# Will this change to a Trainium2 kernel pass its check?

The kernel runs 3 model parts in a row (falcon, hunyuan, whisper) on the 8 cores of one Trainium2 chip. It is written with Tile and Bass and kept as a source tree under src/, which a build step joins into one file. The check builds it, runs it in the instruction-level simulator with the race detector on, and compares the outputs with a reference. The source before the change passes.

## The change

~~~diff
--- a/src/falcon/norm1.py
+++ b/src/falcon/norm1.py
@@ -6,13 +6,13 @@
         self.env = env
         self.xt = [span.take(D * 2) for _ in range(5)]
         self.xn = [span.take(D * 2) for _ in range(2)]
-        self.st = [span.sub(512) for _ in range(2)]
+        self.st = [span.sub(512) for _ in range(3)]
     def fetch(self, i):
         x = self.env.tile("f_xt", [128, D], BF, self.xt[i % len(self.xt)])
         self.env.nc.sync.dma_start(out=x[:], in_=self.env.ins["falcon_x"][128 * i:128 * i + 128, :])
         return x
     def factors(self, xs, turn):
-        env, nc, n, span = self.env, self.env.nc, len(xs), self.st[turn % 2].again()
+        env, nc, n, span = self.env, self.env.nc, len(xs), self.st[turn % 3].again()
         stats = env.tile("f_n1_st", [128, n, 4, 6], F32, span)
         mv = env.tile("f_n1_mv", [128, n, 2], F32, span)
         inv, shift = (env.tile(name, [128, n], F32, span) for name in ("f_n1_inv", "f_n1_shift"))
--- a/src/falcon/norm2.py
+++ b/src/falcon/norm2.py
@@ -19,9 +19,8 @@
         inv_sqrt(env, self.inv[:], self.mv[:, 1:2], EPS, self.small, "f_n2")
         for n in range(4):
             c = slice(512 * n, 512 * n + 512)
-            nc.vector.tensor_scalar(self.h[:, c], self.x1[:, c], self.mv[:, 0:1], self.inv[:], ALU.subtract, ALU.mult)
-            nc.vector.tensor_tensor(self.h[:, c], self.h[:, c], self.gain[:, c], ALU.mult)
-            nc.vector.tensor_tensor(self.h[:, c], self.h[:, c], self.bias[:, c], ALU.add)
+            nc.vector.scalar_tensor_tensor(self.h[:, c], self.x1[:, c], self.mv[:, 0:1], self.gain[:, c], ALU.subtract, ALU.mult)
+            nc.vector.scalar_tensor_tensor(self.h[:, c], self.h[:, c], self.inv[:], self.bias[:, c], ALU.mult, ALU.add)
     def send(self, piece, everyone, span, bank):
         env = self.env
         mine = env.tile("f_h2t", [128, KD, PIECE], BF, span)
--- a/src/falcon/stages.py
+++ b/src/falcon/stages.py
@@ -32,11 +32,14 @@
         env.stream.pump("f_wv1")
         xs += [n1.fetch(i) for i in range(2, 5)]
         h_at = [span.take(KD * 256 * 2) for _ in range(2)]
-        hs = []
+        hs, rows = [], []
+        def statistics(g):
+            i0, n = GROUPS[g]
+            rows.append(n1.factors(xs[i0:i0 + n], g))
         def turn(g):
             i0, n = GROUPS[g]
+            inv, shift = rows[g]
             hs.append(env.tile("f_h", [128, KD, 128 * n], BF, h_at[g % 2]))
-            inv, shift = n1.factors(xs[i0:i0 + n], g)
             for i in range(i0, i0 + n):
                 j = slice(i - i0, i - i0 + 1)
                 n1.run(i, xs[i], inv[:, j], shift[:, j], hs[g], 128 * (i - i0), (0, 1))
@@ -45,6 +48,7 @@
                 elif i + 5 == TILES:
                     env.stream.pump()
         with env.tc.manual_schedule(engines={ENG.DVE}):
+            statistics(0)
             cols = self.cols = raw.turn(plan.small, 7)
             self.cols_tile = raw.tile
             fold = Fold(env, cols, bv, plan.small)
@@ -52,13 +56,16 @@
             turn(0)
             fold.query_key(0, parts[0], 7)
             fold.query_key(1, parts[1], 7)
+            statistics(1)
             for g, (i0, n) in enumerate(GROUPS):
                 part = hs[g], 128 * i0, 128 * n
                 qkv.query_key(env, plan, fold, *part, (2, 3, 4, 5))
+                if g == 0:
+                    fold.value(parts[2], 7)
+                if g + 2 < len(GROUPS):
+                    statistics(g + 2)
                 if g + 1 < len(GROUPS):
                     turn(g + 1)
-                if g == 0:
-                    fold.value(parts[2], 7)
                 last = qkv.value(env, plan, fold, *part, (6, 7))
                 if g == 1:
                     position_rows(env, plan, span.sub(15 * 1024), last)
@@ -101,7 +108,7 @@
         mix.project(env, self.all_mix, self.b_o, self.norm, (0, 1, 2, 3))
         env.stream.side(loads[KD // 4 - 1], plan.rest.start + 75008)
         self.norm.finish()
-        env.fill(3.0)
+        env.fill(2.5)
     def send(self):
         env = self.env
         span = self.plan.rest.again()
@@ -119,7 +126,7 @@
         env.stream.hold(self.alls[3][:])
         env.stream.side(self.last_down, self.plan.rest.start + 62464)
         env.stream.pump()
-        env.fill(8.0)
+        env.fill(6.0)
     def up(self, between):
         env = self.env
         for q, (hid, first) in enumerate(((self.hid_x, 0), (self.hid_x, 256), (self.hid_y, 0), (self.hid_b, 0))):
~~~

## Review

The change adds a third statistics slot, reorders statistics ahead of turns, fuses the second norm into two scalar_tensor_tensor operations and shortens two fills. How does src/falcon/stages.py place the memory and order the work?

~~~text
$ cat -n src/falcon/stages.py | sed -n '1,80p'
1	from src.common.arena import Span
2	from src.common.order import merge, run
3	from src.common.owners import BLOCKS, rows_in_order
4	from src.common.types import BF, ENG, F32
5	from src.common.vectors import Columns, row, spread
6	from src.falcon import ffn, mix, qkv
7	from src.falcon.alibi import constant_rows, position_rows
8	from src.falcon.attend import Attend
9	from src.falcon.config import D, E, HEADS, KD, MH, PIECE, T, TILES
10	from src.falcon.fold import Fold
11	from src.falcon.norm1 import Norm1
12	from src.falcon.norm2 import Norm2
13	from src.falcon.plan import Plan, ffn_loads as plan_loads
14	from src.falcon.scores import RowMax
15	from src.sbuf_map import ATT, SMALL
16	GROUPS = ((0, 1), (1, 1), (2, 2), (4, 2), (6, 2))
17	class Falcon:
18	    def __init__(self, env, sbuf_map):
19	        work = sbuf_map.work.again()
20	        self.env, self.plan = env, Plan(env, work.sub(SMALL, "falcon small"), work.sub(ATT, "falcon att"), work.sub(work.left, "falcon rest"))
21	    def projections(self):
22	        env, plan, ins = self.env, self.plan, self.env.ins
23	        span = plan.rest.again()
24	        n1 = Norm1(env, span)
25	        vec = [(n, ins[f"falcon_{n}"], 128) for n in ("g_a", "b_a", "b_q", "b_k", "b_up")]
26	        raw = Columns(env, "f_vec", vec, span, env.stream.first)
27	        bv = row(env, "f_bv", ins["falcon_b_v"], plan.small)
28	        constant_rows(env, plan)
29	        xs = [n1.fetch(0)]
30	        env.stream.pump("f_wk1")
31	        xs.append(n1.fetch(1))
32	        env.stream.pump("f_wv1")
33	        xs += [n1.fetch(i) for i in range(2, 5)]
34	        h_at = [span.take(KD * 256 * 2) for _ in range(2)]
35	        hs = []
36	        def turn(g):
37	            i0, n = GROUPS[g]
38	            hs.append(env.tile("f_h", [128, KD, 128 * n], BF, h_at[g % 2]))
39	            inv, shift = n1.factors(xs[i0:i0 + n], g)
40	            for i in range(i0, i0 + n):
41	                j = slice(i - i0, i - i0 + 1)
42	                n1.run(i, xs[i], inv[:, j], shift[:, j], hs[g], 128 * (i - i0), (0, 1))
43	                if i + 5 < TILES:
44	                    xs.append(n1.fetch(i + 5))
45	                elif i + 5 == TILES:
46	                    env.stream.pump()
47	        with env.tc.manual_schedule(engines={ENG.DVE}):
48	            cols = self.cols = raw.turn(plan.small, 7)
49	            self.cols_tile = raw.tile
50	            fold = Fold(env, cols, bv, plan.small)
51	            parts = [[env.stream.take(f"f_w{w}{part}") for part in range(2)] for w in "qkv"]
52	            turn(0)
53	            fold.query_key(0, parts[0], 7)
54	            fold.query_key(1, parts[1], 7)
55	            for g, (i0, n) in enumerate(GROUPS):
56	                part = hs[g], 128 * i0, 128 * n
57	                qkv.query_key(env, plan, fold, *part, (2, 3, 4, 5))
58	                if g + 1 < len(GROUPS):
59	                    turn(g + 1)
60	                if g == 0:
61	                    fold.value(parts[2], 7)
62	                last = qkv.value(env, plan, fold, *part, (6, 7))
63	                if g == 1:
64	                    position_rows(env, plan, span.sub(15 * 1024), last)
65	        env.stream.done(*[f"f_w{w}{part}" for part in range(2) for w in "qkv"])
66	    def attention(self, before_mix):
67	        env, plan, ins = self.env, self.plan, self.env.ins
68	        span = plan.rest.again()
69	        self.all_mix = env.tile("f_all_mix", [128, 2, 8, 128], BF, span)
70	        mixes = [env.tile("f_mix", [128, 8, 128], BF, span) for _ in range(2)]
71	        top, att = RowMax(env, plan, span), Attend(env, plan, span)
72	        self.own = env.tile("f_own", [128, D], BF, span)
73	        mix.fetch_own(env, ins["falcon_x"], self.own)
74	        self.gain, self.bias = spread(env, "f_gm", ins["falcon_g_m"], 128, span), spread(env, "f_bm", ins["falcon_b_m"], 128, span)
75	        self.b_o = row(env, "f_bo", ins["falcon_b_o"], plan.small)
76	        self.b_down = row(env, "f_bdn", ins["falcon_b_down"], plan.small)
77	        before_mix(Span(plan.rest.start + 48 * 1024, plan.rest.end - plan.rest.start - 48 * 1024))
78	        def close(head):
79	            run(att.pending)
80	            if head % 2:
~~~

Lines 24 to 64 showed the order: statistics reads xs entries that turn appends, fold.value shares bank 7 with the other folds, and span.sub(15 * 1024) is taken after h_at. Open hazards: overlap or overflow in the span from the extra 512 bytes, slot reuse of statistics, and DVE order. How does Norm1 allocate and use its slots?

~~~text
$ cat -n src/falcon/norm1.py | sed -n '1,60p'
1	from src.common.norms import inv_sqrt
2	from src.common.types import ACTF, ALU, BF, F32
3	from src.falcon.config import D, EPS, KD
4	class Norm1:
5	    def __init__(self, env, span):
6	        self.env = env
7	        self.xt = [span.take(D * 2) for _ in range(5)]
8	        self.xn = [span.take(D * 2) for _ in range(2)]
9	        self.st = [span.sub(512) for _ in range(2)]
10	    def fetch(self, i):
11	        x = self.env.tile("f_xt", [128, D], BF, self.xt[i % len(self.xt)])
12	        self.env.nc.sync.dma_start(out=x[:], in_=self.env.ins["falcon_x"][128 * i:128 * i + 128, :])
13	        return x
14	    def factors(self, xs, turn):
15	        env, nc, n, span = self.env, self.env.nc, len(xs), self.st[turn % 2].again()
16	        stats = env.tile("f_n1_st", [128, n, 4, 6], F32, span)
17	        mv = env.tile("f_n1_mv", [128, n, 2], F32, span)
18	        inv, shift = (env.tile(name, [128, n], F32, span) for name in ("f_n1_inv", "f_n1_shift"))
19	        for j, x in enumerate(xs):
20	            for c in range(4):
21	                nc.vector.bn_stats(stats[:, j, c, :], x[:, 512 * c:512 * c + 512])
22	            nc.vector.bn_aggr(mv[:, j, :], stats[:, j, :, :])
23	        inv_sqrt(env, inv[:], mv[:, :, 1], EPS, span, "f_n1")
24	        nc.vector.scalar_tensor_tensor(shift[:], mv[:, :, 0], -1.0, inv[:], ALU.mult, ALU.mult)
25	        return inv, shift
26	    def run(self, i, x, inv, shift, h, at, banks):
27	        env, nc = self.env, self.env.nc
28	        xn = env.tile("f_xn", [128, D], BF, self.xn[i % 2])
29	        nc.scalar.activation(xn[:], x[:], ACTF.Identity, bias=shift, scale=inv)
30	        for half in range(2):
31	            ps = env.bank("f_n1_ps", [128, 8, 128], BF, banks[half])
32	            for j in range(8):
33	                k = 8 * half + j
34	                nc.tensor.transpose(ps[:, j, :], xn[:, 128 * k:128 * k + 128], env.consts.ident[:])
35	            nc.scalar.copy(h[:, 8 * half:8 * half + 8, at:at + 128], ps[:])
~~~

The printed Norm1.factors calls inv_sqrt with the statistics span itself, so scratch lies in the slot too. What does inv_sqrt in src/common/norms.py allocate, and on which engines does it run?

~~~text
$ cat -n src/common/norms.py | sed -n '1,50p'
1	from contextlib import nullcontext
2	from concourse import mybir
3	from src.common.types import ALU, AX, BF, F32
4	def inv_sqrt(env, out, in_, eps, span, name):
5	    nc, shape = env.nc, list(in_.shape)
6	    v, half, a = (env.tile(name + n, shape, F32, span) for n in ("_v", "_h", "_a"))
7	    nc.vector.tensor_scalar_add(v[:], in_, eps)
8	    bits = a[:].bitcast(mybir.dt.int32)
9	    nc.vector.tensor_scalar(bits, v[:].bitcast(mybir.dt.int32), 1, None, ALU.logical_shift_right)
10	    nc.vector.tensor_scalar(half[:], in_, eps, -0.5, ALU.add, ALU.mult)
11	    nc.vector.tensor_scalar(out.bitcast(mybir.dt.int32), bits, -1.0, float(0x5F3759DF), ALU.mult, ALU.add)
12	    for _ in range(3):
13	        if shape[1] == 1:
14	            nc.vector.scalar_tensor_tensor(a[:], out, half[:], out, ALU.mult, ALU.mult)
15	        else:
16	            nc.vector.tensor_tensor(a[:], out, out, ALU.mult)
17	            nc.vector.tensor_tensor(a[:], a[:], half[:], ALU.mult)
18	        nc.vector.scalar_tensor_tensor(out, a[:], 1.5, out, ALU.add, ALU.mult)
19	def row_stats(env, x, eps, span, name):
20	    nc, (p, width) = env.nc, x.shape
21	    parts = next(n for n in range(-(-width // 512), 9) if width % n == 0)
22	    step = width // parts
23	    stats = env.tile(name + "_st", [p, parts, 6], F32, span)
24	    mv = env.tile(name + "_mv", [p, 2], F32, span)
25	    for c in range(parts):
26	        nc.vector.bn_stats(stats[:, c, :], x[:, c * step:(c + 1) * step])
27	    nc.vector.bn_aggr(mv[:], stats[:])
28	    inv = env.tile(name + "_inv", [p, 1], F32, span)
29	    inv_sqrt(env, inv[:], mv[:, 1:2], eps, span, name)
30	    return mv[:, 0:1], inv[:]
31	def normalize(env, out, x, mean, inv):
32	    env.nc.vector.tensor_scalar(out, x, mean, inv, ALU.subtract, ALU.mult)
33	def head_norm(env, out, xs, heads, width, eps, span, name):
34	    nc, p, every = env.nc, xs[0].shape[0], heads * len(xs)
35	    sq = env.tile(name + "_sq", [p, every, width], F32, span)
36	    total, inv = (env.tile(name + n, [p, every], F32, span) for n in ("_sum", "_inv"))
37	    views = [x.rearrange("p (h e) -> p h e", h=heads) for x in xs]
38	    for j, x in enumerate(views):
39	        nc.scalar.square(sq[:, heads * j:heads * j + heads, :], x)
40	    nc.vector.reduce_sum(total[:], sq[:], axis=AX.X)
41	    inv_sqrt(env, inv[:], total[:], width * eps, span, name)
42	    for j, x in enumerate(views):
43	        h = slice(heads * j, heads * j + heads)
44	        nc.vector.tensor_tensor(out[:, h, :], x, inv[:, h].unsqueeze(2).broadcast_to([p, heads, width]), ALU.mult)
45	def norm_turn(env, out, x, eps, scale, shift, span, name, banks, fill=0.0, opened=nullcontext):
46	    nc, (n, d) = env.nc, x.shape
47	    mean, inv = row_stats(env, x, eps, span, name)
48	    xn = env.tile(name + "_xn", [n, d], BF, span)
49	    normalize(env, xn[:], x, mean, inv)
50	    env.fill(fill)
~~~

Norm1 slots hold 192 + 32 + 32 + 32 + 3 * 32 = 384 of 512 bytes for two tiles, so a slot does not overflow. The shift of 512 bytes in rest is open, as are the statistics reuse and both fills. Where in src are rest, raw offsets and map sizes written down?

~~~text
$ grep -rnE 'rest|1024|ATT|SMALL|\.start \+|def fill|manual_schedule' src
src/hunyuan/stages.py:19:        self.small = keep.sub(1024)
src/hunyuan/stages.py:33:        span = temp.sub(6 * 1024)
src/hunyuan/stages.py:138:        temp = span.sub(15 * 1024)
src/hunyuan/stages.py:162:        env, nc, span = self.env, self.env.nc, Span(self.map.qkv.start + 8448, 6144)
src/hunyuan/stages.py:163:        temp = Span(self.map.cross.start + 12288, 6144)
src/hunyuan/stages.py:166:        self.x_more = env.tile("h_x_more", [MORE, D], F32, self.map.late_x.start + D * 6)
src/hunyuan/config.py:7:MEM, MEM_D = 256, 1024
src/hunyuan/config.py:13:BLOCKS3 = ((0, 512), (512, 512), (1024, 384))
src/sbuf_map.py:4:CONST, RING, HAND, KEEP = 2560, 57 * 1024, 5632, 27 * 1024
src/sbuf_map.py:5:SMALL, ATT = 10 * 1024, 25088
src/sbuf_map.py:15:        w, rest = work.start, work.start + SMALL + ATT
src/sbuf_map.py:16:        assert ATT == HALL + X1
src/sbuf_map.py:20:        self.hall = at(w + SMALL, HALL, "h of all tokens")
src/sbuf_map.py:21:        self.late_x = at(rest, 16384, "x1, xb and rows")
src/sbuf_map.py:22:        p0 = rest + 16384
src/sbuf_map.py:32:        self.audio = at(w, SMALL + HALL - 2560, "cross keys and values")
src/sbuf_map.py:33:        self.audio_w = at(w + SMALL + HALL, 8192, "w_ck"), at(work.end - 8192, 8192, "w_cv")
src/sbuf_map.py:34:        self.frames_t = self.audio.end, self.qkv.start + 11008
src/whisper/stages.py:16:        env, ins, temp = self.env, self.env.ins, Span(self.map.hand.start + 4096, 1536)
src/schedule.py:21:    with pools[0] as sbuf, pools[1] as psum, tc.manual_schedule(engines={ENG.SP, ENG.PE, ENG.Pool}):
src/schedule.py:50:    x_at = sbuf_map.hand.start + D * 2
src/common/turn.py:9:    nc, per = env.nc, 1024 // rows
src/common/order.py:22:    def fill(self, us):
src/common/env.py:6:    def fill(self, us):
src/common/softmax.py:11:        nc.tensor.matmul(ps[0:at + 2, i, :], pad[:, tiles.start + i, 0:at + 2], env.consts.ident[0:p, 0:p], start=True, stop=True)
src/common/softmax.py:18:        steps = [(w, values(j)) for j, w in weights(tiles.start + i)]
src/common/norms.py:51:    per = 1024 // n
src/falcon/stages.py:15:from src.sbuf_map import ATT, SMALL
src/falcon/stages.py:20:        self.env, self.plan = env, Plan(env, work.sub(SMALL, "falcon small"), work.sub(ATT, "falcon att"), work.sub(work.left, "falcon rest"))
src/falcon/stages.py:23:        span = plan.rest.again()
src/falcon/stages.py:47:        with env.tc.manual_schedule(engines={ENG.DVE}):
src/falcon/stages.py:64:                    position_rows(env, plan, span.sub(15 * 1024), last)
src/falcon/stages.py:68:        span = plan.rest.again()
src/falcon/stages.py:77:        before_mix(Span(plan.rest.start + 48 * 1024, plan.rest.end - plan.rest.start - 48 * 1024))
src/falcon/stages.py:100:        self.norm = Norm2(env, self.own, self.x1, self.gain, self.bias, plan.small, plan.rest.start + 4096)
src/falcon/stages.py:102:        env.stream.side(loads[KD // 4 - 1], plan.rest.start + 75008)
src/falcon/stages.py:107:        span = self.plan.rest.again()
src/falcon/stages.py:113:        mine = Span(self.plan.rest.start + 70912, 4096)
src/falcon/stages.py:120:        env.stream.side(self.last_down, self.plan.rest.start + 62464)
src/falcon/config.py:1:T, D, HID = 1024, 2048, 8192
(46 lines in all)
~~~

The two shortened fills stand in the rest of src/falcon/stages.py, which is not printed yet. What surrounds env.fill(3.0) and env.fill(8.0)?

~~~text
$ cat -n src/falcon/stages.py | sed -n '77,150p'
77	        before_mix(Span(plan.rest.start + 48 * 1024, plan.rest.end - plan.rest.start - 48 * 1024))
78	        def close(head):
79	            run(att.pending)
80	            if head % 2:
81	                pair = head // 2
82	                with env.exchange.open(self.all_mix[:, pair, :, :]) as ex:
83	                    att.turn(rows[pair], mixes[pair][:], 7)
84	                    ex.all_to_all(mixes[pair][:])
85	        rows = [env.tile("f_rows", [128, TILES, 2 * E], BF, at) for at in att.rows_at]
86	        run(top.run(0, (0, 1, 2)))
87	        for head in range(HEADS):
88	            top.rows(head, 7)
89	            if head:
90	                close(head - 1)
91	            following = top.run(head + 1, (0, 1, 2)) if head + 1 < HEADS else iter(())
92	            merge(att.head(head, rows[head // 2], (3, 4), (5, 6)), following, 2)
93	        close(HEADS - 1)
94	        env.stream.hold(self.all_mix[:, 1, :, :])
95	    def output(self):
96	        env, plan = self.env, self.plan
97	        self.x1 = env.tile("f_x1", [128, D], F32, plan.att.end - D * 4)
98	        loads = plan_loads(env.ins)
99	        self.last_down = loads[-1]
100	        self.norm = Norm2(env, self.own, self.x1, self.gain, self.bias, plan.small, plan.rest.start + 4096)
101	        mix.project(env, self.all_mix, self.b_o, self.norm, (0, 1, 2, 3))
102	        env.stream.side(loads[KD // 4 - 1], plan.rest.start + 75008)
103	        self.norm.finish()
104	        env.fill(3.0)
105	    def send(self):
106	        env = self.env
107	        span = self.plan.rest.again()
108	        self.hid_x = env.tile("f_hidx", [128, MH, 512], BF, span)
109	        self.hid_y = env.tile("f_hidy", [128, MH, 256], BF, span)
110	        self.hid_b = env.tile("f_hidb", [128, MH, 256], BF, span)
111	        self.slots = span.again_from()
112	        self.alls = [env.tile("f_h2all", [128, 8, KD, PIECE], BF, span) for _ in range(4)]
113	        mine = Span(self.plan.rest.start + 70912, 4096)
114	        self.norm.send(0, self.alls[0], mine, 4)
115	        env.stream.hold(self.alls[0][:])
116	        env.stream.done(*[f"f_wo1{r}" for r in range(8)], last=f"f_wup{KD - 8}")
117	        for q in range(1, 4):
118	            self.norm.send(q, self.alls[q], mine, 4 + q % 2)
119	        env.stream.hold(self.alls[3][:])
120	        env.stream.side(self.last_down, self.plan.rest.start + 62464)
121	        env.stream.pump()
122	        env.fill(8.0)
123	    def up(self, between):
124	        env = self.env
125	        for q, (hid, first) in enumerate(((self.hid_x, 0), (self.hid_x, 256), (self.hid_y, 0), (self.hid_b, 0))):
126	            between.get(q, lambda: None)()
127	            ffn.up(env, (self.cols_tile, self.cols["b_up"]), self.alls[q], hid, first, (0, 1, 2, 3))
128	        env.stream.done(*[f"f_wup{k}" for k in range(0, KD - 4, 4)])
129	    def down_first(self, hand_over):
130	        env = self.env
131	        self.y = env.tile("f_y", [128, D], BF, hand_over)
132	        at = [self.slots.take(ffn.SLOT) for _ in range(ffn.SENDS + ffn.RECVS)]
133	        self.down = ffn.Down(env, self.b_down, self.x1, self.y, self.hid_x, self.hid_y, self.hid_b, at[:ffn.SENDS], at[ffn.SENDS:])
134	        first = self.down.first((0, 1, 2, 3), (4, 5))
135	        self.later = self.down.later((6, 7), (6, 7))
136	        env.filler.add(self.later.products())
137	        run(first)
138	    def sum_columns(self):
139	        self.env.stream.done(*[f"f_wdn{m}" for m in range(0, MH - 2, 2)])
140	        run(self.later.sums(slice(0, 2)))
141	    def close(self):
142	        env = self.env
143	        yield from self.later.sums(slice(2, 4))
144	        self.every = env.nc.dram_tensor("falcon_every", [8, 128, D], BF, addr_space="Shared")
145	        env.exchange.gather(self.every[:, :, :], self.y[:], "R p f -> S R p f", "late")
146	    def store(self):
147	        for block in BLOCKS:
148	            dst, src = rows_in_order(self.every, *block, D)(self.env.outs[0])
149	            self.env.nc.sync.dma_start(out=dst, in_=src)
~~~

Projections need 28672 + 3 * 512 + raw + 16384 + 15360 bytes of rest at most; src/schedule.py line 21 fixes SP, PE and Pool by program order. The fills are unresolved. What do fill and behind do in src/common/order.py?

~~~text
$ cat -n src/common/order.py | sed -n '1,80p'
1	from collections import deque
2	from concourse import mybir
3	from src.common.types import F32
4	WARM_US, WARM_BANK = 0.133, 7
5	def run(gen):
6	    for _ in gen:
7	        pass
8	def merge(main, other, ahead=0):
9	    gens = [other] * ahead + [main]
10	    for g in gens:
11	        next(g, None)
12	    live = [main, other]
13	    while live:
14	        for g in list(live):
15	            if next(g, live) is live:
16	                live.remove(g)
17	class Fill:
18	    def __init__(self, env):
19	        self.env, self.queue = env, deque()
20	    def add(self, gen):
21	        self.queue.append(gen)
22	    def fill(self, us):
23	        while self.queue and us > 0:
24	            took = next(self.queue[0], None)
25	            if took is None:
26	                self.queue.popleft()
27	            else:
28	                us -= took
29	        self.warm(us)
30	    def warm(self, us):
31	        n = int(us / WARM_US)
32	        if n > 0:
33	            ps, zeros = self.env.bank("warm_ps", [128, 256], F32, WARM_BANK), self.env.consts.idle
34	            for _ in range(n):
35	                self.env.nc.tensor.matmul(ps[:], zeros[:, 0:128], zeros, start=True, stop=True)
36	    def finish(self, count=None):
37	        for _ in range(len(self.queue) if count is None else count):
38	            run(self.queue.popleft())
39	def behind(env, inst, other):
40	    env.tc.add_manual_dep(getattr(inst, "ins", inst), other.ins.name, mybir.DependencyInfo(mybir.DependencyClass.Sync, mybir.DependencyReason.DATA), reason="order")
41	def pe_us(columns, matmuls=0):
42	    return columns / 1950.0 + 0.003 * matmuls
~~~

The manual schedule of SP, PE and Pool stands in src/schedule.py line 21, with other layers beside falcon. In which order are projections, attention, output and send emitted?

~~~text
$ cat -n src/schedule.py | sed -n '1,80p'
1	from src.common.arena import Arena
2	from src.common.consts import Consts
3	from src.common.env import Env
4	from src.common.evac import Evac
5	from src.common.exchange import Exchange
6	from src.common.order import Fill
7	from src.common.pipeline import Pipeline
8	from src.common.stream import Stream
9	from src.common.types import BF, ENG
10	from src.falcon import plan as falcon_plan
11	from src.falcon.stages import Falcon
12	from src.hunyuan import plan as hunyuan_plan
13	from src.hunyuan.config import D, OWN
14	from src.hunyuan.stages import Hunyuan
15	from src.sbuf_map import SbufMap
16	from src.whisper import plan as whisper_plan
17	from src.whisper.config import D as WD, T as WT
18	from src.whisper.stages import Whisper
19	def run(tc, ins, outs):
20	    pools = tc.sbuf_pool(name="sbuf", bufs=1), tc.psum_pool(name="psum", bufs=1)
21	    with pools[0] as sbuf, pools[1] as psum, tc.manual_schedule(engines={ENG.SP, ENG.PE, ENG.Pool}):
22	        env, sbuf_map = Env(tc, ins, outs, Arena(sbuf, psum)), SbufMap()
23	        env.consts = Consts(env, sbuf_map.const)
24	        env.exchange, env.evac, env.filler = Exchange(env), Evac(env), Fill(env)
25	        env.stream, env.pipeline = Stream(env, sbuf_map.ring), Pipeline(env)
26	        ffn = falcon_plan.ffn_loads(ins)
27	        env.stream.plan(falcon_plan.qkv_loads(ins) + falcon_plan.out_loads(ins) + ffn[:3] + ffn[4:-1])
28	        env.stream.plan(hunyuan_plan.loads(ins) + whisper_plan.loads(ins))
29	        layers(env, sbuf_map)
30	def layers(env, sbuf_map):
31	    falcon, hunyuan, whisper = Falcon(env, sbuf_map), Hunyuan(env, sbuf_map), Whisper(env, sbuf_map)
32	    falcon.projections()
33	    falcon.attention(hunyuan.fetch)
34	    env.filler.add(hunyuan.before(sbuf_map.hall.again(), (6, 7)))
35	    falcon.output()
36	    falcon.send()
37	    def send_before():
38	        env.filler.finish()
39	        hunyuan.send_before()
40	    falcon.up({1: send_before, 3: lambda: hunyuan.modulation(6)})
41	    falcon.down_first(sbuf_map.hand.again())
42	    whisper.fetch_vectors()
43	    hunyuan.attention_input(falcon.y[0:OWN, 0:D])
44	    env.filler.finish()
45	    hunyuan.projections(falcon.sum_columns)
46	    env.filler.add(falcon.close())
47	    hunyuan.attention(whisper)
48	    hunyuan.cross_attention()
49	    hunyuan.norm3()
50	    x_at = sbuf_map.hand.start + D * 2
51	    x = env.tile("w_x", [WT, WD], BF, x_at)
52	    hunyuan.feed_next(x[:])
53	    env.fill(4.0)
54	    def close():
55	        env.filler.finish()
56	        hunyuan.store()
57	    whisper.run(x, x_at, falcon.store, close)
~~~

Fill.fill pulls generator steps of hunyuan.before until the microseconds are used, so the shorter fills move real work, not only warming; send_before finishes the queue. src/schedule.py line 34 adds hunyuan.before on hall with banks 6 and 7 before output and send. What does it read and write, step by step, in src/hunyuan/stages.py?

~~~text
$ cat -n src/hunyuan/stages.py | sed -n '14,84p'
14	from src.hunyuan.self_attn import SelfAttention
15	class Hunyuan:
16	    def __init__(self, env, sbuf_map):
17	        self.env, self.map = env, sbuf_map
18	        keep = sbuf_map.keep.again()
19	        self.small = keep.sub(1024)
20	        self.keep = keep.sub(keep.left)
21	    def fetch(self, temp):
22	        env, ins = self.env, self.env.ins
23	        w_mod, w_ckv = plan.loads_before(ins)
24	        env.stream.side(w_ckv, temp)
25	        self.text = cross_kv.inputs(env, temp)
26	        self.cond = modulate.inputs(env, temp)
27	        self.w_up0 = plan.up_loads(ins)[0]
28	        self.vec = (Columns(env, "h_gain", [(n, ins[f"hunyuan_g_{n}"], E) for n in ("qn", "kn", "cqn", "ckn")], self.small),
29	                    Columns(env, "h_bup", [("b", ins["hunyuan_b_up"], 128)], self.small))
30	        env.stream.side(w_mod, self.keep.start)
31	    def before(self, temp, banks):
32	        env, keep = self.env, self.keep
33	        span = temp.sub(6 * 1024)
34	        temp = temp.sub(temp.left)
35	        self.k_all = env.tile("h_k_all", [128, 8, MINE, MEM], BF, keep)
36	        self.v_all = env.tile("h_v_all", [128, 8, 2, MINE, V_W], BF, keep)
37	        g = self.vec[0].turn(self.small, banks[0])
38	        for n in g:
39	            env.nc.vector.tensor_scalar_mul(g[n], g[n], ROOT * (SCALE if "q" in n else 1.0))
40	        self.gain = {n: v[0:E, :] for n, v in g.items()}
41	        self.b_up = self.vec[1].turn(self.small, banks[1])["b"]
42	        yield 0.1
43	        silu = modulate.condition(env, self.cond[0], span, banks[0])
44	        self.finish_kv = yield from cross_kv.run(env, *self.text, self.gain["ckn"], self.k_all, self.v_all, temp, banks)
45	        every = yield from modulate.compute(env, silu, self.cond[1], span, banks)
46	        self.mod_at = every, keep.sub(keep.left), span
47	    def send_before(self):
48	        every, span, temp = self.mod_at
49	        raw, self.gates = modulate.fetch(self.env, every, span, temp)
50	        self.finish_kv()
51	        self.mod_at = raw, span
52	    def modulation(self, bank):
53	        self.mod = modulate.columns(self.env, *self.mod_at, bank)
54	    def attention_input(self, x):
55	        env, ins, temp = self.env, self.env.ins, self.map.tail.again()
56	        self.x = x
57	        self.rows = rows_of(env, "h_bqkv", [ins[f"hunyuan_b_{n}"] for n in "qkv"], temp), row(env, "h_bo", ins["hunyuan_b_o"], temp)
58	        mine = env.tile("h_ht", [128, KD, OWN], BF, temp)
59	        self.h = env.tile("h_hall", [128, KD, T], BF, self.map.hall.start)
60	        @contextmanager
61	        def opened():
62	            with env.exchange.open(self.h[:].rearrange("p k (r t) -> p k r t", t=OWN)) as ex:
63	                yield lambda: ex.gather(mine[:], "R p k t -> S p k R t")
64	        norm_turn(env, mine, x, EPS, self.mod[1], self.mod[0], temp, "h_n1", (0, 1), 6.0, opened)
65	        env.stream.hold(self.h[:])
66	    def projections(self, between):
67	        env, nc, span = self.env, self.env.nc, self.map.qkv.again()
68	        q, k = (env.tile(n, [128, MINE, T], BF, span) for n in ("h_q", "h_k"))
69	        v = env.tile("h_v", [128, TILES, MINE, V_W], BF, span)
70	        self.mix = env.tile("h_mix", [OWN, 8, MINE, E], BF, span)
71	        nc.gpsimd.memset(q[64:128, :, :], 0.0)
72	        nc.gpsimd.memset(k[64:128, :, :], 0.0)
73	        nc.gpsimd.memset(k[M_ROW:M_ROW + 2, :, :], 1.0)
74	        nc.gpsimd.memset(v[:, :, :, E:V_W], 1.0)
75	        project = qkv.Project(env, self.h, self.rows[0], (self.gain["qn"], self.gain["kn"]), q, k, v, self.map.exps)
76	        ps = project.multiply(0, (0, 1, 2, 3), 4)
77	        for pair in range(qkv.PAIRS):
78	            n = project.norm(pair, ps)
79	            if pair + 1 < qkv.PAIRS:
80	                ps = project.multiply(pair + 1, (0, 1, 2, 3), 4)
81	            else:
82	                env.stream.done("h_wqkv")
83	                env.fill(3.0)
84	            if pair == 0:
~~~

The steps of hunyuan.before read text, cond and w_ckv in the span from rest + 49152, where sends also place tiles. Which step reads which input, and what microseconds does each yield, in cross_kv.py?

~~~text
$ cat -n src/hunyuan/cross_kv.py | sed -n '1,60p'
1	from src.common.norms import head_norm
2	from src.common.turn import turn_all
3	from src.common.types import BF, F32
4	from src.common.vectors import add_row, rows_of
5	from src.hunyuan.config import E, EPS, KM, MEM, MEM_D, MINE, V_W
6	def inputs(env, temp):
7	    mem = env.tile("h_mem", [128, 2, MEM_D], BF, temp)
8	    env.stream.load(mem[:], env.ins["hunyuan_mem"][:, :].rearrange("(j p) c -> p j c", p=128))
9	    return mem, rows_of(env, "h_bckv", [env.ins["hunyuan_b_ck"], env.ins["hunyuan_b_cv"]], temp)
10	def run(env, mem, bias, gain, k_all, v_all, temp, banks):
11	    nc = env.nc
12	    mem_t = env.tile("h_mem_t", [128, 2, KM, 128], BF, temp)
13	    k_mine = env.tile("h_k_mine", [128, MINE, MEM], BF, temp)
14	    nc.gpsimd.memset(k_mine[64:128, :, :], 0.0)
15	    v_mine = env.tile("h_v_mine", [128, 2, MINE, V_W], BF, temp)
16	    nc.vector.memset(v_mine[:], 1.0)
17	    w, norms = env.stream.take("h_wckv"), []
18	    for j in range(2):
19	        turn_all(env, mem_t[:, j, :, :], mem[:, j, :], 128, 128, KM, banks[j:j + 1])
20	        yield 0.6
21	    for j in range(2):
22	        ps = env.bank("h_ckv_ps", [128, 2 * MINE * E], F32, banks[j])
23	        add_row(env, ps[:], bias[:], 128)
24	        for k in range(KM):
25	            nc.tensor.matmul(ps[:], mem_t[:, j, k, :], w[:, k, :], start=False, stop=k == KM - 1)
26	        norms.append(env.tile("h_kn", [128, MINE, E], BF, temp))
27	        head_norm(env, norms[j][:], [ps[:, 0:MINE * E]], MINE, E, EPS, temp, "h_ck")
28	        env.evac.copy(v_mine[:, j, :, 0:E], ps[:, MINE * E:].rearrange("p (h e) -> p h e", h=MINE))
29	        yield 1.5
30	    def finish():
31	        for j, kn in enumerate(norms):
32	            turn_all(env, k_mine[:, :, 128 * j:128 * j + 128], kn[:].rearrange("p h e -> p (h e)"), 128, E, MINE, banks[j:j + 1], scale=gain)
33	        both = (k_all[:].rearrange("p r h t -> p r (h t)"), v_all[:].rearrange("p r j h e -> p r (j h e)"))
34	        mine = (k_mine[:].rearrange("p h t -> p (h t)"), v_mine[:].rearrange("p j h e -> p (j h e)"))
35	        env.exchange.run([(out, in_, {"repeat": "R p f -> S p R f"}) for out, in_ in zip(both, mine)], "side")
36	    return finish
~~~

The modulation follows in the same generator. What does src/hunyuan/modulate.py allocate, yield and send, and on which engine?

~~~text
$ cat -n src/hunyuan/modulate.py | sed -n '1,60p'
1	from src.common.types import ACTF, ALU, BF, F32
2	from src.common.vectors import add_row, row
3	from src.hunyuan.config import D, KD, OWN
4	WIDTH = 6 * D // 8
5	PART = WIDTH // 3
6	def inputs(env, temp):
7	    cond = env.tile("h_cond", [KD, 128], BF, temp)
8	    env.stream.load(cond[:], env.ins["hunyuan_cond"][0, :].rearrange("(k p) -> k p", p=128))
9	    return cond, row(env, "h_bmod", env.ins["hunyuan_b_mod"], temp)
10	def condition(env, cond, temp, bank):
11	    nc = env.nc
12	    ps = env.bank("h_cond_ps", [128, KD], BF, bank)
13	    nc.tensor.transpose(ps[:], cond[:], env.consts.ident[0:KD, 0:KD])
14	    c = env.tile("h_cond_col", [128, KD], F32, temp)
15	    th = env.tile("h_tanh", [128, KD], F32, temp)
16	    s = env.tile("h_silu", [128, KD], BF, temp)
17	    nc.vector.tensor_copy(c[:], ps[:])
18	    nc.scalar.activation(th[:], c[:], ACTF.Tanh, scale=0.5)
19	    nc.vector.scalar_tensor_tensor(th[:], th[:], 1.0, c[:], ALU.add, ALU.mult)
20	    nc.vector.tensor_scalar_mul(s[:], th[:], 0.5)
21	    return s
22	def compute(env, s, bias, temp, banks):
23	    nc = env.nc
24	    out = env.tile("h_mod_row", [1, WIDTH], F32, temp)
25	    w = env.stream.take("h_wmod")
26	    for n in range(3):
27	        c = slice(PART * n, PART * n + PART)
28	        ps = env.bank("h_mod_ps", [1, PART], F32, banks[n % len(banks)])
29	        add_row(env, ps[:], bias[:, c], 1)
30	        for k in range(KD):
31	            nc.tensor.matmul(ps[:], s[:, k:k + 1], w[:, k, c], start=False, stop=k == KD - 1)
32	        env.evac.copy(out[:, c], ps[:])
33	        yield 2.2
34	    mine = nc.dram_tensor("h_mod_mine", [WIDTH], F32)
35	    every = nc.dram_tensor("h_mod_all", [6 * D], F32)
36	    nc.gpsimd.dma_start(out=mine[:].unsqueeze(0), in_=out[:])
37	    env.exchange.gather(every[:], mine[:], "R e -> S (R e)", "side")
38	    return every
39	def fetch(env, every, span, temp):
40	    raw = env.tile("h_mod_raw", [6 * KD, 128], F32, temp)
41	    env.stream.small(raw[:], every[:].rearrange("(k p) -> k p", p=128))
42	    gates = []
43	    for j in (2, 5):
44	        g = env.tile(f"h_gate{j}", [OWN, D], F32, span)
45	        env.stream.small(g[:], every[D * j:D * j + D].unsqueeze(0).broadcast_to([OWN, D]))
46	        gates.append(g)
47	    return raw, gates
48	def columns(env, raw, span, bank):
49	    nc = env.nc
50	    cols = env.tile("h_mod_col", [128, 6 * KD], F32, span)
51	    ps = env.bank("h_mod_turn", [128, 6 * KD], F32, bank)
52	    nc.tensor.transpose(ps[:], raw[:], env.consts.ident32[0:6 * KD, 0:6 * KD])
53	    nc.vector.tensor_copy(cols[:], ps[:])
54	    for j in (1, 4):
55	        nc.vector.tensor_scalar_add(cols[:, KD * j:KD * j + KD], cols[:, KD * j:KD * j + KD], 1.0)
56	    return [cols[:, KD * j:KD * j + KD] for j in range(6)]
~~~

The offsets need KD, MINE, MEM and PIECE in bytes. Which values do the constants in src/hunyuan/config.py and its neighbours have?

~~~text
$ grep -rnE '^(T|D|E|HID|MEM|HEADS|MH|KD|PIECE|MINE|N4|CHUNKS|SLOT|SENDS|MORE|OWN|TILES|V_W|[A-Z0-9_]+, ?[A-Z])[A-Z0-9_, ]* =' src
src/hunyuan/config.py:2:T, D, HID = 768, 1408, 6144
src/hunyuan/config.py:3:OWN, TILES = OWN2, 6
src/hunyuan/config.py:4:HEADS, E = 16, 88
src/hunyuan/config.py:5:MINE = 2
src/hunyuan/config.py:6:KD, MH = D // 128, HID // 8 // 128
src/hunyuan/config.py:7:MEM, MEM_D = 256, 1024
src/hunyuan/config.py:9:EPS = 1e-6
src/hunyuan/config.py:12:N4 = D // 4
src/hunyuan/config.py:14:CHUNKS = ((0, 3), (3, 3), (6, 3), (9, 2))
src/hunyuan/config.py:16:V_W = E + 2
src/sbuf_map.py:3:TOTAL = 212736
src/sbuf_map.py:4:CONST, RING, HAND, KEEP = 2560, 57 * 1024, 5632, 27 * 1024
src/sbuf_map.py:5:SMALL, ATT = 10 * 1024, 25088
src/whisper/config.py:1:T, D, HID = 96, 1280, 5120
src/whisper/config.py:2:HEADS, E = 5, 64
src/whisper/config.py:4:KD, MH = D // 128, HID // 8 // 128
src/whisper/config.py:5:MEM = 1536
src/whisper/config.py:8:EPS = 1e-5
src/whisper/config.py:10:N4 = D // 4
src/whisper/config.py:11:CHUNKS = ((0, 128), (128, 128), (256, 64))
src/whisper/config.py:13:V_W = E + 2
src/common/owners.py:1:NEXT, MORE, REST = 12, 84, 32
src/common/owners.py:2:OWN2 = NEXT + MORE
src/common/order.py:4:WARM_US, WARM_BANK = 0.133, 7
src/common/exchange.py:4:SLOTS = 128
src/common/types.py:7:ENG = mybir.EngineType
src/falcon/config.py:1:T, D, HID = 1024, 2048, 8192
src/falcon/config.py:2:HEADS, E = 4, 64
src/falcon/config.py:3:EPS = 1e-5
src/falcon/config.py:4:TILES = T // 128
src/falcon/config.py:5:KD = D // 128
src/falcon/config.py:6:MH = HID // 8 // 128
src/falcon/config.py:7:PIECE = 32
src/falcon/config.py:9:V_W = E + 2
src/falcon/ffn.py:8:SLOT, SENDS, RECVS = 3 * OWN2 * 8 * 2, 4, 4
~~~

Terms of 0.1, 0.6, 0.6, 1.5, 1.5 and 2.2 three times show that fill(2.5) stops one 1.5 step earlier, and fill(6.0) stops before the generator ends, so the side gather moves into send_before. Inputs end at 61952 in rest, below last_down at 62464. The order of collectives on one stream stays open. Does the check agree that the changed kernel passes?

## Verdict

1. The change adds a statistics slot, issues statistics earlier, moves fold.value before turn(1), fuses Norm2 and shortens two fills.
2. Slots: two tiles take 192+32+32+32+96=384 of 512 bytes. Slot 0 returns in statistics(3), emitted after turn(0); slot 1 in statistics(4), after turn(1). The last readers (Norm1.run) are emitted earlier.
3. Inputs: turn(0) fetches x 5, turn(1) x 6, turn(2) x 7. statistics(3), which needs x 4 and 5, follows turn(0) and turn(1); statistics(4), which needs x 6 and 7, follows turn(2) too. No list entry is missing.
4. Order: SP, PE, Pool and DVE follow program order here. Bank 7 passes from fold to fold, before qkv.value.
5. Memory: rest is 212736-2560-58368-5632-27648-10240-25088=83200 bytes; projections need 28672+3*512+raw+16384+15360.
6. Norm2: (x-mean)*gain, then *inv+bias, is the same algebra; rounding differs slightly.
7. Fills, the heaviest risk: the steps are 0.1, 0.6, 0.6, 1.5, 1.5 and three of 2.2. fill(2.5) leaves the second 1.5 step to fill(6.0), which leaves the generator's end and its side gather to send_before. The inputs in rest end at 61952, below last_down at 62464 and mine at 70912. finish() still precedes modulate.fetch and finish_kv, whose k_all overlies w_mod.
8. Open: the ordering inside the collectives was not read through; weighed as likely safe, because emission order is kept.

Forecast: passes.

## The check

~~~text
tile_stack_falcon_hunyuan_whisper.py: 47 modules, 2040 lines
Relative error of output 0 in the simulator: 4.585e-03
Relative error of output 1 in the simulator: 4.955e-03
Relative error of output 2 in the simulator: 6.580e-03
1 passed
~~~

## What the pass rests on

The check passed. A single slot would put statistics(2) over the factors that turn(1) has yet to read. What does the library say of a tile placed by offset over one that is still read?

~~~text
$ grep -rnE 'potentially conflicting|offset=N|same bytes|overlapping (tile|offset)|waiting for tile slot|offset: int' lib/concourse
(library or docs, not printed)
~~~

What do the docs on Tile say of a read of an old tile after a new one lies over it?

~~~text
$ grep -rnE 'offset=|offset.*tile|tile.*offset' docs/SKILL.md
(library or docs, not printed)
~~~

Neither grep gave the rule; line 128 of tile_rust.pyi only has the offset argument. The outcome depends on when a tile releases its bytes. What does lib/concourse/tile.py or its stub say on the release of a tile, by emission order or by last use?

~~~text
$ grep -rnE 'releas(e|ed|es) .*(tile|slot)|(tile|slot).* releas(e|ed|es)' lib/concourse/tile.py
(library or docs, not printed)
~~~

The grep for the offset argument pointed to lib/concourse/tile_rust.pyi line 128, inside the pool's tile method. Do the lines around it tell what happens to an earlier tile on the same bytes?

~~~text
$ cat -n lib/concourse/tile_rust.pyi | sed -n '105,165p'
(library or docs, not printed)
~~~

The lines around 128 gave only the arguments and line 2735 of tile.py only named a function, so the release rule was not shown. Under the change the factors of two groups are held at once in emission order. Does the kernel fail, and how, when every group uses slot 0?

In stages.py statistics(g + 2) is emitted before turn(g + 1), so the inv and shift tiles of group g + 1 are still to be read by Norm1.run while group g + 2 writes its own. Slots chosen by turn % 3 keep them on different bytes. With turn % 1 both lie in slot 0. The later writes have only the readers emitted before them to wait for, so the activation of turn(1) should read bytes last written through the tiles of statistics(2), likely reported as a bad read.

~~~diff
--- a/src/falcon/norm1.py
+++ b/src/falcon/norm1.py
@@ -12,7 +12,7 @@
         self.env.nc.sync.dma_start(out=x[:], in_=self.env.ins["falcon_x"][128 * i:128 * i + 128, :])
         return x
     def factors(self, xs, turn):
-        env, nc, n, span = self.env, self.env.nc, len(xs), self.st[turn % 3].again()
+        env, nc, n, span = self.env, self.env.nc, len(xs), self.st[turn % 1].again()
         stats = env.tile("f_n1_st", [128, n, 4, 6], F32, span)
         mv = env.tile("f_n1_mv", [128, n, 2], F32, span)
         inv, shift = (env.tile(name, [128, n], F32, span) for name in ("f_n1_inv", "f_n1_shift"))
~~~

Bad read, likely: Norm1.run's activation in turn(1) reads f_n1_inv or f_n1_shift of group 1 after statistics(2) wrote the same bytes. A cycle found by Tile's scheduler at the build is the less likely outcome.

~~~text
tile_stack_falcon_hunyuan_whisper.py: 47 modules, 2040 lines
Relative error of output 0 in the simulator: 4.585e-03
Relative error of output 1 in the simulator: 4.955e-03
Relative error of output 2 in the simulator: 6.580e-03
1 passed
~~~

The check passed with every group on slot 0, so the slot count guards nothing here; the new factors likely wait for the last reader even where it is emitted later. Another order that the change touched: fold.value, which it moved, still precedes the first qkv.value. What happens when it follows that call?

In stages.py the call fold.value(parts[2], 7) writes fold.bv_row (fold.py line 28) and scales the v weights by g_a, and qkv.value (qkv.py line 25) reads bv_row as the bias row of its matmul. The change moved the call across turn(1), with program order still placing it ahead of the first qkv.value. Once it is emitted after that call, no write of bv_row exists for the matmul of group 0 to wait on, so it should read SBUF that was never written through this tile.

~~~diff
--- a/src/falcon/stages.py
+++ b/src/falcon/stages.py
@@ -60,13 +60,13 @@
             for g, (i0, n) in enumerate(GROUPS):
                 part = hs[g], 128 * i0, 128 * n
                 qkv.query_key(env, plan, fold, *part, (2, 3, 4, 5))
-                if g == 0:
-                    fold.value(parts[2], 7)
                 if g + 2 < len(GROUPS):
                     statistics(g + 2)
                 if g + 1 < len(GROUPS):
                     turn(g + 1)
                 last = qkv.value(env, plan, fold, *part, (6, 7))
+                if g == 0:
+                    fold.value(parts[2], 7)
                 if g == 1:
                     position_rows(env, plan, span.sub(15 * 1024), last)
         env.stream.done(*[f"f_w{w}{part}" for part in range(2) for w in "qkv"])
~~~

Bad read: the simulator likely reports an uninitialized or conflicting read of f_bv_row by the first matmul of qkv.value for group 0. Wrong values in output 0 are the less likely outcome.

~~~text
tile_stack_falcon_hunyuan_whisper.py: 47 modules, 2040 lines
E   concourse.bass_interp.WorkerFailure: Worker process crashed during simulation: 1 (exit code 1), 2 (exit code 1), 3 (exit code 1), 4 (exit code 1), 5 (exit code 1), 6 (exit code 1), 7 (exit code 1), 8 (exit code 1)
E   Worker 1 raised RuntimeError: Attempt to read data for sbuf tensor f_bv_row_208 (id: 38) accessed memory that's uninitialized [len(self.mem_ids) = 448]
E   caused by RuntimeError: in instruction I-492: OpDebugInfo(OpDebugInfoData { op_name: None, tensorizer_id: None, filename: Some("tile_stack_falcon_hunyuan_whisper.py"), lineno: Some(411), bass_funcname: Some("common_vectors__add_row"), kernel_name: Some("test_tile_stack_falcon_hunyuan_whisper:timed_kernel"), 
E   (The other workers' errors are in this exception's `raised`, and on stderr.)
1 failed
~~~

## Why

In src/falcon/stages.py the change moves fold.value ahead of turn(1), and it still precedes the first qkv.value, whose matmul reads the f_bv_row that fold.value writes. With the call emitted after that qkv.value, worker 1 stopped on an uninitialized read of f_bv_row in common_vectors__add_row. The runs do not isolate the shorter fills, the later side gather or the fused Norm2. The verdict of passes was right. The first try slipped in holding that later writes have only the readers emitted before them to wait for: with turn % 1, statistics(2) was emitted onto the factors that turn(1) had yet to read, and the kernel passed with the same relative errors. In these runs, fold.value emitted before the first qkv.value went with a pass, and emitted after it with a failure.

Read before the verdict: src/falcon/stages.py:1-80, src/falcon/norm1.py:1-60, src/common/norms.py:1-50, src/falcon/stages.py:77-150, src/common/order.py:1-80, src/schedule.py:1-80, src/hunyuan/stages.py:14-84, src/hunyuan/cross_kv.py:1-60, src/hunyuan/modulate.py:1-60.
